# Will this change to a Trainium2 kernel pass its check?

The kernel runs 3 model parts in a row (pe, gru, lumina) on the 8 cores of one Trainium2 chip. It is written with Tile and Bass and kept as a source tree under src/, which a build step joins into one file. The check builds it, runs it in the instruction-level simulator with the race detector on, and compares the outputs with a reference. The source before the change passes.

## The change

~~~diff
--- a/src/common/softmax.py
+++ b/src/common/softmax.py
@@ -1,19 +1,17 @@
 from src.common.names import ACT, AXIS, P
 class Pass:
     def __init__(self, banks):
-        self.banks, self.count, self.written, self.read, self.before = banks, 0, {}, {}, None
+        self.banks, self.count, self.written, self.read = banks, 0, {}, {}
     def take(self, k):
         u = self.count
         self.count += 1
-        if u == 0 and self.before:
-            k.pe.after(*self.before)
         if u >= len(self.banks):
             k.pe.after(*self.read[u - len(self.banks)])
         return u, self.banks[u % len(self.banks)]
 def max_unit(k, ring, q, keys, k0, n, out):
     nc = k.nc
     u, bank = ring.take(k)
-    ps = k.sb.bank(bank, 2)
+    ps = k.sb.bank(bank, -(-n // 512))
     for at in range(0, n, 512):
         m = min(512, n - at)
         inst = nc.tensor.matmul(ps[:, at : at + m], lhsT=q, rhs=keys[:, k0 + at : k0 + at + m], start=True, stop=True)
--- a/src/pe/attention.py
+++ b/src/pe/attention.py
@@ -1,29 +1,39 @@
 from src.common import banks, softmax, tables
 from src.common.names import AXIS, P
 from src.pe.config import CHUNKS, SCALE, TILES
-PIECES = ((0, 640), (640, 640))
-BANKS_MAX, BANKS_SCORE, BANKS_OUT = banks.of("max")[::2], banks.of("score"), banks.of("out")
+PIECES = ((0, 512), (512, 768))
+BANKS_MAX, BANKS_SCORE, BANKS_OUT, BANKS_EARLY = banks.of("max")[::2], banks.of("score"), banks.of("out"), banks.of("tile")
 JOBS = [(j, h) for j in range(len(CHUNKS)) for h in range(2)]
 LEAD = 1
+EARLY = 2
 LATER = (1, 3)
 class State:
-    def __init__(self):
+    def __init__(self, k):
         self.max_ring, self.score_ring = softmax.Pass(BANKS_MAX), softmax.Pass(BANKS_SCORE)
+        self.early_ring = softmax.Pass(BANKS_EARLY)
         self.rows, self.scored, self.weighed, self.inverse, self.divided = {}, {}, {}, {}, {}
-def max_units(k, s, job):
+        self.first, self.maxes = [], []
+        for i, job in enumerate(JOBS):
+            first, second, finish = max_units(k, self, job, self.early_ring if i < EARLY else self.max_ring)
+            (self.first if i < EARLY else self.maxes).extend(first)
+            self.maxes += [*second, finish]
+    def early(self, k, count):
+        for _ in range(count):
+            self.first.pop(0)()
+def max_units(k, s, job, ring):
     sb, nc = k.sb, k.nc
     j, h = job
     _, _, t0, n, _, _ = CHUNKS[j]
     tiles = n // P
     def unit(t, i):
         k0, width = PIECES[i]
-        softmax.max_unit(k, s.max_ring, sb.pe_qa[:, h, t0 + t * P : t0 + (t + 1) * P], sb.pe_ka[:, h], k0, width, sb.pe_m2[:, h, t, i : i + 1])
+        softmax.max_unit(k, (ring, s.max_ring)[i], sb.pe_qa[:, h, t0 + t * P : t0 + (t + 1) * P], sb.pe_ka[:, h], k0, width, sb.pe_m2[:, h, t, i : i + 1])
     def finish():
         m = sb.pe_m1[:, h, 0:tiles]
         k.dve.after(*s.max_ring.read[s.max_ring.count - 1])
         mark = k.dve.mark(nc.vector.reduce_max(out=m, in_=sb.pe_m2[:, h, 0:tiles], axis=AXIS.X))
         s.rows[job] = softmax.max_rows(k, m, mark, tiles, s.max_ring, sb.pe_qa[64:65, h, t0 : t0 + n], k.dve)
-    return [lambda t=t, i=i: unit(t, i) for i in range(2) for t in range(tiles)] + [finish]
+    return [lambda t=t: unit(t, 0) for t in range(tiles)], [lambda t=t: unit(t, 1) for t in range(tiles)], finish
 def units_of(job):
     tiles = 512 // CHUNKS[job[0]][3]
     return [(job, t, tiles) for t in range(0, TILES, tiles)]
@@ -64,27 +74,22 @@
         k.pool.after(k.dve, s.divided[job])
         k.x.scatter(f"mix{j}", sb.pe_mixall[:, :, own : own + each], sb.pe_mix[:, :, own : own + each])
 def begin(k, p, n):
-    s = State()
-    s.maxes = [call for job in JOBS for call in max_units(k, s, job)]
-    for t in (0, 1):
-        p.turns[t, 1].hold(k.pe)
-    p.turns[0, 0].hold(k.pe)
+    for which in range(2):
+        p.turns[0, which].hold(k.pe)
     k.pe.after(k.pool, p.blank)
     k.pe.after(k.act, n.copied[TILES - 1])
-    early, s.max_ring = s.max_ring, softmax.Pass(BANKS_MAX[:1])
-    for _ in range(4):
-        s.maxes.pop(0)()
-    early.before, s.max_ring = s.max_ring.read[3], early
-    return s
+    return State(k)
 def run(k, p, s):
-    p.turns[2, 1].hold(k.pe)
+    for i in (1, 2):
+        p.turns[i, 1].hold(k.pe)
     for which in range(2):
         k.pe.after(k.act, p.raw[2, which])
+    k.pe.after(*s.early_ring.read[s.early_ring.count - 1])
     tables.use(k, tables.ATTENTION)
     maxes = s.maxes
     units = [unit for job in JOBS for unit in units_of(job)]
     later = {}
-    for _ in range(9 - 4):
+    for _ in range(5):
         maxes.pop(0)()
     p.rest()
     for _ in range(LEAD):
--- a/src/pe/first.py
+++ b/src/pe/first.py
@@ -36,8 +36,8 @@
         self.make = self.angles.spread(self.k, [(sb.pe_angn[:, a, c[0] : c[0] + c[1]], by_block(out, c)) for a, out in enumerate((sb.pe_cosT, sb.pe_sinT))])
     def table(self, i):
         self.tables[i] = self.make()
-    def rotate(self, i, which, bank=None):
-        project.turn(self.k, self.p, i, CHUNKS[i], self.tables[i], which, bank)
+    def rotate(self, i, which, bank=None, line=None):
+        project.turn(self.k, self.p, i, CHUNKS[i], self.tables[i], which, line or self.k.act, bank)
 def run(k, loads):
     f = First(k, loads)
     f.p.blank = blank(k)
@@ -49,51 +49,55 @@
         f.turn(t)
         f.stats(t + 2)
     f.scale(3)
-    f.fold()
     f.turn(3)
     f.stats(5)
     f.scale(4)
+    f.fold()
+    f.spread(0)
+    f.turn(4)
+    f.scale(5)
+    f.stats(6)
     f.ready(0)
     f.product(0, 1)
-    f.turn(4)
+    f.turn(5)
+    f.table(0)
     f.product(0, 0)
-    f.stats(6)
-    f.scale(5)
-    f.turn(5)
-    f.value_product(0)
     f.stats(7)
+    f.spread(1)
     f.scale(6)
     f.turn(6)
-    f.spread(0)
     f.stats(8)
     f.scale(7)
     f.turn(7)
-    f.table(0)
+    f.value_product(0)
+    f.table(1)
     f.stats(9)
-    f.spread(1)
+    f.spread(2)
     f.scale(8)
+    f.turn(8)
     f.ready(1)
     f.product(1, 1)
-    f.turn(8)
     f.scale(9)
+    f.turn(9)
+    f.rotate(0, 1)
+    f.rotate(0, 0, line=k.dve)
+    f.values(0)
     f.product(1, 0)
-    f.rotate(0, 1)
-    f.turn(9)
-    f.rotate(0, 0)
-    f.values(0)
-    f.value_product(1)
-    f.table(1)
-    f.spread(2)
+    f.table(2)
     f.rotate(1, 1)
+    s = attention.begin(k, f.p, f.n)
+    s.early(k, 2)
     f.ready(2)
     f.product(2, 1)
-    s = attention.begin(k, f.p, f.n)
+    s.early(k, 2)
+    f.rotate(2, 1)
     f.product(2, 0)
-    f.table(2)
+    s.early(k, 2)
+    f.value_product(1)
+    s.early(k, 2)
     f.rotate(1, 0)
     f.values(1)
     f.value_product(2)
-    f.rotate(2, 1)
     p = f.p
     k.norms, p.last, p.angles = f.n, f.marks[2], f.tables[2]
     def rest():
--- a/src/pe/layer.py
+++ b/src/pe/layer.py
@@ -17,7 +17,7 @@
     loads = Loads(k)
     load.x_tiles(k, loads.x)
     consts.load(k, loads.consts)
-    load.projection_weights(k, loads.qkv)
+    load.projection_weights(k, loads.qkv, loads.x[0])
     vectors.load_early(k, loads.early)
     load.angles(k, loads.angles)
     vectors.load_late(k, loads.late)
--- a/src/pe/load.py
+++ b/src/pe/load.py
@@ -13,7 +13,8 @@
     mine = x[bass.ds(k.pid, 1)]
     batch.load(nc.sync, sb.pe_xo[:, 0], mine[0:1, 0:8].squeeze(0))
     batch.load(nc.sync, sb.pe_xo[0:32, 1], mine[0:1, 8:10].squeeze(0))
-def projection_weights(k, batch):
+def projection_weights(k, batch, first):
+    first.done(k.act)
     for i, name in enumerate(("pe_w_q", "pe_w_k", "pe_w_v")):
         batch.load(k.nc.scalar, k.sb.w_qkv[:, i], k.ins[name][:, :].rearrange("(p k) n -> p k n", k=8))
 def output_weights(k):
--- a/src/pe/project.py
+++ b/src/pe/project.py
@@ -50,7 +50,7 @@
             at = t0 + t * P
             inst = nc.tensor.matmul(ps[:, t * P : (t + 1) * P], lhsT=sb.pe_hT[:, c, at : at + P], rhs=sb.w_qkv[:, 2, c], start=(c == 0), stop=(c == KC - 1))
     return k.pe.mark(inst)
-def turn(k, s, i, chunk, tables, which, bank=None):
+def turn(k, s, i, chunk, tables, which, line, bank=None):
     sb = k.sb
     _, _, t0, n, _, _ = chunk
     cols, dst = slice(t0, t0 + n), (sb.pe_qa, sb.pe_ka)[which]
@@ -59,7 +59,7 @@
     mark = rope.products(k, sb.pe_qb[:, i % 2, which, 0:n], (k.act, s.raw[i, which]), sb.pe_cosT[:, cols], sb.pe_sinT[:, cols], t1, t2, before.turned if before else None)
     if before:
         before.hold(k.pe)
-    outs = [(slice(0, 64), dst[0:64, 0, cols], k.act), (slice(64, 128), dst[0:64, 1, cols], k.act)]
+    outs = [(slice(0, 64), dst[0:64, 0, cols], line), (slice(64, 128), dst[0:64, 1, cols], line)]
     s.turns[i, which] = rope.add(k, mark, BANKS_TURN[which] if bank is None else bank, n, t1, t2, outs)
 def values(k, s, i, chunk, mark, bias):
     nc, sb = k.nc, k.sb
~~~

## Review

The diff changes softmax.py, attention.py, first.py, layer.py, load.py and project.py under src/. What does src/pe/first.py hold before the change, in its class and in the order of its calls?

~~~text
$ cat -n src/pe/first.py | sed -n '1,80p'
1	from src.common import banks, rope, tables
2	from src.pe import attention, norm, project
3	from src.pe.config import CHUNKS, TILES, by_block
4	IDLE = {0: 10, 1: 3, 2: 3, 3: 3}
5	def blank(k):
6	    nc, sb = k.nc, k.sb
7	    k.pool.chain(nc.gpsimd.memset(sb.pe_va[:, :, 64:192], 1.0))
8	    k.pool.chain(nc.gpsimd.memset(sb.pe_qa[64:128, :, :], 0.0))
9	    return k.pool.chain(nc.gpsimd.memset(sb.pe_ka[64:128, :, :], 1.0))
10	class First:
11	    def __init__(self, k, loads):
12	        self.k, self.loads, self.n, self.p = k, loads, norm.Norm(), project.Chunks()
13	        self.angles, self.marks, self.tables = rope.Tables(k.sb.pe_angx, project.BANK_SPARE), {}, {}
14	    def stats(self, *tiles):
15	        for t in tiles:
16	            norm.stats(self.k, self.n, t, self.loads.x[t])
17	            norm.rows(self.k, self.n, t)
18	    def scale(self, t):
19	        norm.scale(self.k, self.n, t)
20	    def turn(self, t):
21	        norm.turn(self.k, self.n, t, banks.of("tile"), project.BANK_SPARE, IDLE.get(t, 0))
22	    def fold(self):
23	        self.scaled, self.bias = project.fold(self.k, self.loads.qkv, self.loads.early)
24	    def ready(self, i):
25	        self.k.pe.after(self.k.act, self.n.copied[min(4 * i + 3, TILES - 1)])
26	        self.k.pe.after(self.k.dve, self.scaled)
27	    def product(self, i, which):
28	        project.product(self.k, self.p, i, CHUNKS[i], which)
29	    def value_product(self, i):
30	        self.marks[i] = project.value_product(self.k, self.p, i, CHUNKS[i])
31	    def values(self, i):
32	        project.values(self.k, self.p, i, CHUNKS[i], self.marks[i], self.bias)
33	    def spread(self, i):
34	        sb, c = self.k.sb, CHUNKS[i]
35	        self.loads.angles.done(self.k.pool)
36	        self.make = self.angles.spread(self.k, [(sb.pe_angn[:, a, c[0] : c[0] + c[1]], by_block(out, c)) for a, out in enumerate((sb.pe_cosT, sb.pe_sinT))])
37	    def table(self, i):
38	        self.tables[i] = self.make()
39	    def rotate(self, i, which, bank=None):
40	        project.turn(self.k, self.p, i, CHUNKS[i], self.tables[i], which, bank)
41	def run(k, loads):
42	    f = First(k, loads)
43	    f.p.blank = blank(k)
44	    tables.use(k, tables.GATES)
45	    loads.consts.done(k.pe)
46	    f.stats(0, 1)
47	    for t in range(3):
48	        f.scale(t)
49	        f.turn(t)
50	        f.stats(t + 2)
51	    f.scale(3)
52	    f.fold()
53	    f.turn(3)
54	    f.stats(5)
55	    f.scale(4)
56	    f.ready(0)
57	    f.product(0, 1)
58	    f.turn(4)
59	    f.product(0, 0)
60	    f.stats(6)
61	    f.scale(5)
62	    f.turn(5)
63	    f.value_product(0)
64	    f.stats(7)
65	    f.scale(6)
66	    f.turn(6)
67	    f.spread(0)
68	    f.stats(8)
69	    f.scale(7)
70	    f.turn(7)
71	    f.table(0)
72	    f.stats(9)
73	    f.spread(1)
74	    f.scale(8)
75	    f.ready(1)
76	    f.product(1, 1)
77	    f.turn(8)
78	    f.scale(9)
79	    f.product(1, 0)
80	    f.rotate(0, 1)
~~~

The lines showed class First and the order up to f.rotate(0, 1) at line 80; self.make at line 36 is one slot, so a second spread before table overwrites it. What does src/pe/project.py hold about banks, chunk products, turns and values?

~~~text
$ cat -n src/pe/project.py | sed -n '1,80p'
1	from src.common import banks, rope
2	from src.common.names import ACT, ALU, P
3	from src.pe.config import KC
4	BANK_Q, BANK_K, BANKS_TURN, BANK_V, BANK_SPARE = (banks.of(n) for n in ("q", "k", "pair", "v", "spare"))
5	def fold(k, weights, early):
6	    nc, sb = k.nc, k.sb
7	    weights.done(k.pe)
8	    early.done(k.pe)
9	    ps, pv = sb.bank(BANK_Q), sb.bank(BANK_K)[:, 0:P]
10	    for i in range(2):
11	        for c in range(KC):
12	            nc.tensor.matmul(ps[:, i : i + 1], lhsT=sb.w_qkv[:, i, c], rhs=sb.v_ba[:, c : c + 1], start=(c == 0), stop=False)
13	        inst = nc.tensor.matmul(ps[:, i : i + 1], lhsT=sb.v_bqkv[:, i], rhs=sb.k_ones[0:1, 0:1], start=False, stop=True)
14	    qk = k.pe.mark(inst)
15	    for c in range(KC):
16	        nc.tensor.matmul(pv, lhsT=sb.v_ba[:, c : c + 1].broadcast_to([P, P]), rhs=sb.w_qkv[:, 2, c], start=(c == 0), stop=False)
17	    v = k.pe.mark(nc.tensor.matmul(pv, lhsT=sb.k_ones[0:1, :], rhs=sb.v_bqkv[:, 2], start=False, stop=True))
18	    early.done(k.dve)
19	    gains = k.dve.mark(nc.vector.tensor_copy(sb.v_gaf[:, :], sb.v_ga[:, :]))
20	    k.dve.after(k.pe, qk)
21	    nc.vector.tensor_copy(sb.v_cqk[:, :], ps[:, 0:2])
22	    k.act.after(k.pe, v)
23	    bias = k.act.mark(nc.scalar.copy(sb.pe_cvb[:, :], pv))
24	    k.dve.after(k.pe, v)
25	    k.dve.after(k.dve, gains)
26	    for c in range(KC):
27	        inst = nc.vector.tensor_scalar_mul(sb.w_qkv[:, :, c], sb.w_qkv[:, :, c], sb.v_gaf[:, c : c + 1])
28	    return k.dve.mark(inst), bias
29	class Chunks:
30	    def __init__(self):
31	        self.raw, self.turns, self.values = {}, {}, {}
32	def product(k, s, i, chunk, which):
33	    nc, sb = k.nc, k.sb
34	    _, _, t0, n, _, _ = chunk
35	    ps = sb.bank((BANK_Q, BANK_K)[which])[:, 0:n]
36	    k.pe.after(k.act, s.raw.get((i - 1, which)))
37	    for c in range(KC):
38	        inst = nc.tensor.matmul(ps, lhsT=sb.w_qkv[:, which, c], rhs=sb.pe_hT[:, c, t0 : t0 + n], start=(c == 0), stop=(c == KC - 1))
39	    k.act.after(k.pe, k.pe.mark(inst))
40	    before = s.turns.get((i - 2, which))
41	    k.act.after(k.dve, before.raw if before else None)
42	    s.raw[i, which] = k.act.mark(nc.scalar.activation(out=sb.pe_qb[:, i % 2, which, 0:n], in_=ps, func=ACT.Identity, bias=sb.v_cqk[:, which : which + 1], scale=1.0))
43	def value_product(k, s, i, chunk):
44	    nc, sb = k.nc, k.sb
45	    _, _, t0, n, _, _ = chunk
46	    ps = sb.bank(BANK_V)[:, 0:n]
47	    k.pe.after(k.dve, s.values.get(i - 1))
48	    for t in range(n // P):
49	        for c in range(KC):
50	            at = t0 + t * P
51	            inst = nc.tensor.matmul(ps[:, t * P : (t + 1) * P], lhsT=sb.pe_hT[:, c, at : at + P], rhs=sb.w_qkv[:, 2, c], start=(c == 0), stop=(c == KC - 1))
52	    return k.pe.mark(inst)
53	def turn(k, s, i, chunk, tables, which, bank=None):
54	    sb = k.sb
55	    _, _, t0, n, _, _ = chunk
56	    cols, dst = slice(t0, t0 + n), (sb.pe_qa, sb.pe_ka)[which]
57	    k.dve.after(k.act, tables)
58	    before, t1, t2 = s.turns.get((i - 1, which)), sb.pe_t1[:, which, 0:n], sb.pe_t2[:, which, 0:n]
59	    mark = rope.products(k, sb.pe_qb[:, i % 2, which, 0:n], (k.act, s.raw[i, which]), sb.pe_cosT[:, cols], sb.pe_sinT[:, cols], t1, t2, before.turned if before else None)
60	    if before:
61	        before.hold(k.pe)
62	    outs = [(slice(0, 64), dst[0:64, 0, cols], k.act), (slice(64, 128), dst[0:64, 1, cols], k.act)]
63	    s.turns[i, which] = rope.add(k, mark, BANKS_TURN[which] if bank is None else bank, n, t1, t2, outs)
64	def values(k, s, i, chunk, mark, bias):
65	    nc, sb = k.nc, k.sb
66	    _, _, t0, n, _, _ = chunk
67	    ps = sb.bank(BANK_V)[:, 0:n].rearrange("p (t f) -> p t f", f=P)
68	    a, tiles = t0 // P, n // P
69	    k.dve.after(k.pe, mark)
70	    k.dve.after(k.act, bias)
71	    for h, at in ((0, 0), (1, 192)):
72	        add = sb.pe_cvb[:, 64 * h : 64 * h + 64].unsqueeze(1).broadcast_to([P, tiles, 64])
73	        inst = nc.vector.tensor_tensor(out=sb.pe_va[:, a : a + tiles, at : at + 64], in0=ps[:, :, 64 * h : 64 * h + 64], in1=add, op=ALU.add)
74	    s.values[i] = k.dve.mark(inst)
~~~

The lines of src/pe/first.py up to 80 were printed and the call order after the change, up to def rest, can be rebuilt from the diff. What does src/pe/attention.py hold about the rings, the banks and the waits in begin?

~~~text
$ cat -n src/pe/attention.py | sed -n '1,80p'
1	from src.common import banks, softmax, tables
2	from src.common.names import AXIS, P
3	from src.pe.config import CHUNKS, SCALE, TILES
4	PIECES = ((0, 640), (640, 640))
5	BANKS_MAX, BANKS_SCORE, BANKS_OUT = banks.of("max")[::2], banks.of("score"), banks.of("out")
6	JOBS = [(j, h) for j in range(len(CHUNKS)) for h in range(2)]
7	LEAD = 1
8	LATER = (1, 3)
9	class State:
10	    def __init__(self):
11	        self.max_ring, self.score_ring = softmax.Pass(BANKS_MAX), softmax.Pass(BANKS_SCORE)
12	        self.rows, self.scored, self.weighed, self.inverse, self.divided = {}, {}, {}, {}, {}
13	def max_units(k, s, job):
14	    sb, nc = k.sb, k.nc
15	    j, h = job
16	    _, _, t0, n, _, _ = CHUNKS[j]
17	    tiles = n // P
18	    def unit(t, i):
19	        k0, width = PIECES[i]
20	        softmax.max_unit(k, s.max_ring, sb.pe_qa[:, h, t0 + t * P : t0 + (t + 1) * P], sb.pe_ka[:, h], k0, width, sb.pe_m2[:, h, t, i : i + 1])
21	    def finish():
22	        m = sb.pe_m1[:, h, 0:tiles]
23	        k.dve.after(*s.max_ring.read[s.max_ring.count - 1])
24	        mark = k.dve.mark(nc.vector.reduce_max(out=m, in_=sb.pe_m2[:, h, 0:tiles], axis=AXIS.X))
25	        s.rows[job] = softmax.max_rows(k, m, mark, tiles, s.max_ring, sb.pe_qa[64:65, h, t0 : t0 + n], k.dve)
26	    return [lambda t=t, i=i: unit(t, i) for i in range(2) for t in range(tiles)] + [finish]
27	def units_of(job):
28	    tiles = 512 // CHUNKS[job[0]][3]
29	    return [(job, t, tiles) for t in range(0, TILES, tiles)]
30	def score(k, s, job, t, tiles):
31	    sb, (j, h) = k.sb, job
32	    _, _, t0, n, _, _ = CHUNKS[j]
33	    probs = (sb.pe_PT0, sb.pe_PT1)[h]
34	    if t == 0:
35	        k.pe.after(k.dve, s.rows[job])
36	    free = (k.pe, s.weighed.get((j - 1, h, t + tiles - 1)))
37	    keys = [sb.pe_ka[:, h, u * P : (u + 1) * P] for u in range(t, t + tiles)]
38	    s.scored[job, t] = softmax.score_unit(k, s.score_ring, sb.pe_qa[:, h, t0 : t0 + n], keys, n, SCALE, probs[:, t : t + tiles, 0:n], free)
39	def value(k, s, job, t, tiles):
40	    sb, (j, h) = k.sb, job
41	    n = CHUNKS[j][3]
42	    probs = (sb.pe_PT0, sb.pe_PT1)[h]
43	    if t == 0:
44	        k.pe.after(k.dve, s.divided.get((j - 1, h)))
45	    for u in range(t, t + tiles):
46	        s.weighed[j, h, u] = softmax.value_unit(k, sb.bank(BANKS_OUT[h])[:, 0:n], sb.pe_va[:, u, h * P : h * P + P], probs[:, u, 0:n], s.scored[job, t], u == 0, u == TILES - 1)
47	def invert(k, s, job):
48	    sb, (j, h) = k.sb, job
49	    n = CHUNKS[j][3]
50	    mine, sums = softmax.halves(h == 1)
51	    k.act.after(k.pe, s.weighed[j, h, TILES - 1])
52	    k.act.after(k.dve, s.divided.get((j - 1, h)))
53	    k.act.chain(softmax.log(k, sb.pe_ln[mine, 0:n], sb.bank(BANKS_OUT[h])[sums, 0:n]))
54	    s.inverse[job] = k.act.mark(softmax.inverse(k, sb.pe_rl[mine, 0:n], sb.pe_ln[mine, 0:n]))
55	def divide(k, s, job):
56	    sb, (j, h) = k.sb, job
57	    _, _, _, n, each, own = CHUNKS[j]
58	    mine = softmax.halves(h == 1)[0]
59	    src = sb.bank(BANKS_OUT[h])[mine, 0:n].rearrange("p (c w) -> p c w", w=each)
60	    rec = sb.pe_rl[mine, 0:n].rearrange("p (c w) -> p c w", w=each)
61	    k.dve.after(k.act, s.inverse[job])
62	    s.divided[job] = k.dve.mark(k.nc.vector.tensor_mul(sb.pe_mix[mine, :, own : own + each], src, rec))
63	    if h == 1:
64	        k.pool.after(k.dve, s.divided[job])
65	        k.x.scatter(f"mix{j}", sb.pe_mixall[:, :, own : own + each], sb.pe_mix[:, :, own : own + each])
66	def begin(k, p, n):
67	    s = State()
68	    s.maxes = [call for job in JOBS for call in max_units(k, s, job)]
69	    for t in (0, 1):
70	        p.turns[t, 1].hold(k.pe)
71	    p.turns[0, 0].hold(k.pe)
72	    k.pe.after(k.pool, p.blank)
73	    k.pe.after(k.act, n.copied[TILES - 1])
74	    early, s.max_ring = s.max_ring, softmax.Pass(BANKS_MAX[:1])
75	    for _ in range(4):
76	        s.maxes.pop(0)()
77	    early.before, s.max_ring = s.max_ring.read[3], early
78	    return s
79	def run(k, p, s):
80	    p.turns[2, 1].hold(k.pe)
~~~

Lines 66 to 80 showed the begin function that the change rewrites; begin waits turns 0 and 1 of keys, turn 0 of queries, blank and copied. What does src/common/softmax.py do with ring.take, sb.bank widths, marks, and the max_rows function?

~~~text
$ cat -n src/common/softmax.py | sed -n '1,80p'
1	from src.common.names import ACT, AXIS, P
2	class Pass:
3	    def __init__(self, banks):
4	        self.banks, self.count, self.written, self.read, self.before = banks, 0, {}, {}, None
5	    def take(self, k):
6	        u = self.count
7	        self.count += 1
8	        if u == 0 and self.before:
9	            k.pe.after(*self.before)
10	        if u >= len(self.banks):
11	            k.pe.after(*self.read[u - len(self.banks)])
12	        return u, self.banks[u % len(self.banks)]
13	def max_unit(k, ring, q, keys, k0, n, out):
14	    nc = k.nc
15	    u, bank = ring.take(k)
16	    ps = k.sb.bank(bank, 2)
17	    for at in range(0, n, 512):
18	        m = min(512, n - at)
19	        inst = nc.tensor.matmul(ps[:, at : at + m], lhsT=q, rhs=keys[:, k0 + at : k0 + at + m], start=True, stop=True)
20	    ring.written[u] = k.pe.mark(inst)
21	    k.dve.after(k.pe, ring.written[u])
22	    ring.read[u] = (k.dve, k.dve.mark(nc.vector.reduce_max(out=out, in_=ps[:, 0:n], axis=AXIS.X)))
23	def max_rows(k, m, mark, count, ring, q_row, copier):
24	    nc = k.nc
25	    u, bank = ring.take(k)
26	    ps = k.sb.bank(bank)[64:65, 0 : count * P]
27	    k.pe.after(k.dve, mark)
28	    for i in range(count):
29	        inst = nc.tensor.matmul(ps[:, i * P : (i + 1) * P], lhsT=m[:, i : i + 1], rhs=k.sb.k_minus[:, :], start=True, stop=True)
30	    ring.written[u] = k.pe.mark(inst)
31	    copier.after(k.pe, ring.written[u])
32	    copy = nc.scalar.copy if copier is k.act else nc.vector.tensor_copy
33	    ring.read[u] = (copier, copier.mark(copy(q_row, ps)))
34	    return ring.read[u][1]
35	def score_unit(k, ring, q, keys, n, scale, probs, probs_free):
36	    nc = k.nc
37	    u, bank = ring.take(k)
38	    ps = k.sb.bank(bank)[:, 0 : len(keys) * n].rearrange("p (t n) -> p t n", n=n)
39	    for t, tile in enumerate(keys):
40	        inst = nc.tensor.matmul(ps[:, t], lhsT=tile, rhs=q, start=True, stop=True)
41	    ring.written[u] = k.pe.mark(inst)
42	    k.act.after(k.pe, ring.written[u])
43	    k.act.after(*probs_free)
44	    ring.read[u] = (k.act, k.act.mark(nc.scalar.activation(out=probs, in_=ps, func=ACT.Exp, scale=scale)))
45	    return ring.read[u][1]
46	def value_unit(k, out, values, probs, probs_mark, first, last):
47	    k.pe.after(k.act, probs_mark)
48	    return k.pe.mark(k.nc.tensor.matmul(out, lhsT=values, rhs=probs, start=first, stop=last))
49	def halves(odd):
50	    return (slice(64, 128), slice(0, 64)) if odd else (slice(0, 64), slice(64, 128))
51	def log(k, out, sums):
52	    return k.nc.scalar.activation(out=out, in_=sums, func=ACT.Ln)
53	def inverse(k, out, logs):
54	    return k.nc.scalar.activation(out=out, in_=logs, func=ACT.Exp, scale=-1.0)
~~~

The banks are taken by name through banks.of, and the change adds the name tile to the attention phase. Which lines of src/common hold class and function definitions?

~~~text
$ grep -rnE '^class |^def |    def |^[A-Z_]+ = |of\(' src/common
src/common/stages.py:1:STAGES = ("start", "qkv", "att", "wo", "up", "down", "gru", "gru_out", "l_in", "l_qkv", "l_att", "l_wo", "l_ff", "l_down", "end")
src/common/norm.py:2:def affine(k, line, out, x, scale, shift):
src/common/norm.py:6:def sums(k, parts, bank, n):
src/common/norm.py:12:def root(k, bank, n, mark, width, eps, ln, rstd):
src/common/norm.py:19:def feature_norm(k, x, x_mark, parts, c, sq, ln, rstd, chunks, n, width, eps, banks, out, gain, bias, idle=None):
src/common/norm.py:46:def short_norm(k, x_mark, x, xb, c, sq, ln, rstd, chunks, n, width, eps, banks, out, gain, bias, idle, follow):
src/common/warm.py:1:def warm(k, bank, count):
src/common/arena.py:4:BANK = 512
src/common/arena.py:5:WIDTH = {BF: 2, F32: 4}
src/common/arena.py:6:def row_bytes(shape, dtype):
src/common/arena.py:11:def clash(a, b):
src/common/arena.py:16:class Arena:
src/common/arena.py:17:    def __init__(self, nc, rows):
src/common/arena.py:28:    def whole(self, names):
src/common/arena.py:31:    def bank(self, first, count=1):
src/common/arena.py:33:    def bank_bf(self, first, count=1):
src/common/sections.py:3:def passage(k, name, uses, rows=(), sends=()):
src/common/banks.py:2:ROWS = (
src/common/banks.py:51:def checked(rows):
src/common/banks.py:59:TABLE = checked(ROWS)
src/common/banks.py:60:def of(name):
src/common/lines.py:1:class Line:
src/common/lines.py:2:    def __init__(self, tc, engine, name):
src/common/lines.py:7:    def mark(self, inst):
src/common/lines.py:11:    def chain(self, inst):
src/common/lines.py:15:    def after(self, line, value):
src/common/lines.py:19:class Batch:
src/common/lines.py:20:    def __init__(self, tc, name):
src/common/lines.py:22:    def load(self, engine, out, in_):
src/common/lines.py:26:    def done(self, line):
src/common/stream.py:1:LANES = 6
src/common/stream.py:2:class Stream:
src/common/stream.py:3:    def __init__(self, tc, sp):
src/common/stream.py:8:    def push(self, key, out, in_, free=(), most=LANES):
src/common/stream.py:17:    def pieces(self, key, parts, free=(), most=LANES):
src/common/stream.py:21:    def wait(self, line, key):
src/common/stream.py:25:    def arrived(self, line, i):
src/common/tables.py:1:ATTENTION = "natural_log_exp_and_others"
src/common/tables.py:2:GELU = "gelu_apprx_tanh_and_others"
src/common/tables.py:3:GATES = "sigmoid_and_others"
(96 lines in all)
~~~

src/common/banks.py has the bank table. Which banks do max, score, out, tile, q, k, pair, v and spare occupy?

~~~text
$ cat -n src/common/banks.py | sed -n '1,64p'
1	from src.common.stages import STAGES
2	ROWS = (
3	    ("tile", (0, 1), "start", "qkv", ()),
4	    ("q", (2,), "start", "qkv", ()),
5	    ("k", (3,), "start", "qkv", ()),
6	    ("pair", (4, 5), "start", "qkv", ()),
7	    ("v", (6,), "start", "qkv", ()),
8	    ("spare", (7,), "start", "qkv", ()),
9	    ("max", (0, 1, 2, 3), "qkv", "att", ("tile", "q", "k")),
10	    ("score", (4, 5), "att", "att", ()),
11	    ("out", (6, 7), "att", "att", ()),
12	    ("own", (2, 3), "wo", "wo", ()),
13	    ("wo", (0, 1, 2, 3), "wo", "wo", ("own",)),
14	    ("norm", (4, 5), "wo", "wo", ()),
15	    ("mod", (7,), "wo", "up", ()),
16	    ("warm_wo", (6,), "wo", "wo", ()),
17	    ("up", (0, 1, 2, 3, 6, 7, 4, 5), "up", "up", ("mod",)),
18	    ("down", (0, 1, 2, 3), "down", "down", ()),
19	    ("rows0", (4, 7), "gru_out", "gru_out", ()),
20	    ("gate_rx", (0, 1), "gru", "gru", ()),
21	    ("gate_z", (2, 3), "gru", "gru", ()),
22	    ("gate_h", (4,), "gru", "gru", ()),
23	    ("state", (5, 6), "down", "gru", ()),
24	    ("warm_gru", (7,), "gru", "gru", ()),
25	    ("shift", (7, 3), "gru", "gru", ("gate_z", "warm_gru")),
26	    ("angles", (1,), "gru", "gru", ("gate_rx",)),
27	    ("late", (1, 3), "gru", "gru_out", ("gate_rx", "gate_z", "shift", "angles")),
28	    ("norm_x", (0, 2), "gru_out", "l_in", ()),
29	    ("rows1_late", (5,), "gru_out", "l_in", ()),
30	    ("warm_in", (3,), "l_in", "l_in", ()),
31	    ("pack", (0, 1, 2), "l_qkv", "l_qkv", ()),
32	    ("mean", (3, 4, 5), "l_qkv", "l_qkv", ()),
33	    ("l_v", (6, 7), "l_qkv", "l_qkv", ()),
34	    ("l_score", (0, 1, 2), "l_att", "l_att", ()),
35	    ("l_max", (3, 4, 5), "l_att", "l_att", ()),
36	    ("l_out", (3, 4, 5), "l_att", "l_att", ("l_max",)),
37	    ("l_row", (6, 7), "l_att", "l_att", ()),
38	    ("warm_att", (7,), "l_att", "l_att", ("l_row",)),
39	    ("early", (7,), "l_att", "l_att", ("l_row", "warm_att")),
40	    ("part", (0, 1, 2, 6), "l_wo", "l_wo", ()),
41	    ("sum", (7, 0), "l_wo", "l_wo", ("part",)),
42	    ("rows1_early", (2,), "l_wo", "l_wo", ("part",)),
43	    ("l_norm", (3, 4), "l_wo", "l_wo", ()),
44	    ("warm_wo2", (5,), "l_wo", "l_wo", ()),
45	    ("gate", (0, 2), "l_ff", "l_ff", ()),
46	    ("gated", (1, 6), "l_ff", "l_ff", ()),
47	    ("part2", (3, 4, 5, 7), "l_down", "l_down", ()),
48	    ("sum2", (0, 6), "l_down", "l_down", ()),
49	    ("rows2", (1, 2), "l_down", "l_down", ()),
50	)
51	def checked(rows):
52	    stage, table = STAGES.index, {}
53	    for i, (name, banks, first, last, _) in enumerate(rows):
54	        for other, others, a, b, _ in rows[:i]:
55	            meet = stage(first) <= stage(b) and stage(a) <= stage(last) and set(banks) & set(others)
56	            assert not meet or other in rows[i][4], (other, name)
57	        table[name] = banks
58	    return table
59	TABLE = checked(ROWS)
60	def of(name):
61	    banks = TABLE[name]
62	    return banks[0] if len(banks) == 1 else banks
~~~

src/common/lines.py holds the semaphores of Line and Batch. How do mark, chain and after count and wait, also with the value None, and what does Batch.done do?

~~~text
$ cat -n src/common/lines.py | sed -n '1,40p'
1	class Line:
2	    def __init__(self, tc, engine, name):
3	        self.e, self.name = engine, name
4	        self.sem = tc.alloc_semaphore(f"line_{name}")
5	        self.n = 0
6	        self.seen = {}
7	    def mark(self, inst):
8	        inst.then_inc(self.sem, 1)
9	        self.n += 1
10	        return self.n
11	    def chain(self, inst):
12	        value = self.mark(inst)
13	        self.after(self, value)
14	        return value
15	    def after(self, line, value):
16	        if value and self.seen.get(line.name, 0) < value:
17	            self.e.wait_ge(line.sem, value)
18	            self.seen[line.name] = value
19	class Batch:
20	    def __init__(self, tc, name):
21	        self.name, self.sem, self.n = name, tc.alloc_semaphore(f"batch_{name}"), 0
22	    def load(self, engine, out, in_):
23	        engine.dma_start(out=out, in_=in_).then_inc(self.sem, 16)
24	        self.n += 16
25	        return self
26	    def done(self, line):
27	        if line.seen.get(self.name, 0) < self.n:
28	            line.e.wait_ge(self.sem, self.n)
29	            line.seen[self.name] = self.n
~~~

project.turn calls rope.products and rope.add with the outs list whose line the change makes variable. What do spread, make, products, add and hold do in src/common/rope.py?

~~~text
$ cat -n src/common/rope.py | sed -n '1,80p'
1	from src.common.names import P
2	class Tables:
3	    def __init__(self, wide, bank):
4	        self.wide, self.bank, self.turned, self.copied = wide, bank, 0, 0
5	    def add(self, k, jobs):
6	        self.spread(k, jobs)()
7	    def spread(self, k, jobs):
8	        nc, sb = k.nc, k.sb
9	        k.pool.after(k.pe, self.turned)
10	        for i, (angles, _) in enumerate(jobs):
11	            n = angles.shape[1]
12	            for h in range(2):
13	                src = angles.unsqueeze(3).broadcast_to([P, n, 32, 2])
14	                spread = k.pool.mark(nc.gpsimd.tensor_copy(self.wide[:, 4 * i : 4 * i + n, h], src))
15	        return lambda: self.turn(k, jobs, spread)
16	    def turn(self, k, jobs, spread):
17	        nc, sb = k.nc, k.sb
18	        k.pe.after(k.pool, spread)
19	        k.pe.after(k.act, self.copied)
20	        ps = sb.bank_bf(self.bank)
21	        for i, (angles, _) in enumerate(jobs):
22	            for t in range(angles.shape[1]):
23	                src = self.wide[:, 4 * i + t].rearrange("p h i two -> p (h i two)")
24	                inst = nc.tensor.transpose(ps[:, (4 * i + t) * P : (4 * i + t + 1) * P], src, sb.k_ident[:, :])
25	        self.turned = k.pe.mark(inst)
26	        k.act.after(k.pe, self.turned)
27	        for i, (angles, out) in enumerate(jobs):
28	            cols = ps[:, 4 * i * P : (4 * i + angles.shape[1]) * P]
29	            self.copied = k.act.mark(nc.scalar.copy(out, cols.rearrange("p (t c b) -> p t c b", c=8, b=16)))
30	        return self.copied
31	class Turn:
32	    def __init__(self, raw, turned, read):
33	        self.raw, self.turned, self.read = raw, turned, read
34	    def hold(self, line):
35	        for pair in self.read:
36	            line.after(*pair)
37	def products(k, raw, raw_mark, cos, sin, t1, t2, free):
38	    k.dve.after(*raw_mark)
39	    k.dve.after(k.pe, free)
40	    k.nc.vector.tensor_mul(t1, raw, cos)
41	    return k.dve.mark(k.nc.vector.tensor_mul(t2, raw, sin))
42	def add(k, mark, bank, n, t1, t2, outs):
43	    nc, sb = k.nc, k.sb
44	    ps = sb.bank(bank)[:, 0:n]
45	    k.pe.after(k.dve, mark)
46	    nc.tensor.matmul(ps, lhsT=sb.k_ident[:, :], rhs=t1, start=True, stop=False)
47	    turned = k.pe.mark(nc.tensor.matmul(ps, lhsT=sb.k_turn[:, :], rhs=t2, start=False, stop=True))
48	    read = []
49	    for rows, dst, line in outs:
50	        line.after(k.pe, turned)
51	        read.append((line, line.mark((nc.scalar.copy if line is k.act else nc.vector.tensor_copy)(dst, ps[rows]))))
52	    return Turn(mark, turned, read)
~~~

The order of scale, turn, stats and fold is altered in src/pe/first.py. Which banks and waits do stats, rows, scale and turn of src/pe/norm.py use?

~~~text
$ cat -n src/pe/norm.py | sed -n '1,80p'
1	from src.common import consts
2	from src.common.warm import warm
3	from src.common.names import ALU
4	from src.pe.config import CHUNKS, EPS, KC
5	class Norm:
6	    def __init__(self):
7	        self.stats, self.roots, self.rows, self.turned, self.copied = {}, {}, {}, {}, {}
8	def stats(k, s, t, x_batch):
9	    nc, sb, slot = k.nc, k.sb, t % 3
10	    x = sb.pe_x[:, t]
11	    x_batch.done(k.dve)
12	    nc.vector.bn_stats(sb.v_st[:, slot, 0], x[:, 0:512])
13	    m = k.dve.mark(nc.vector.bn_stats(sb.v_st[:, slot, 1], x[:, 512:1024]))
14	    k.dve.after(k.dve, m)
15	    s.stats[t] = k.dve.mark(nc.vector.bn_aggr(sb.v_mv[:, slot], sb.v_st[:, slot].rearrange("p a b -> p (a b)")))
16	def rows(k, s, t):
17	    nc, sb, slot = k.nc, k.sb, t % 3
18	    rs = sb.v_rs[:, slot : slot + 1]
19	    k.pool.after(k.dve, s.stats[t])
20	    k.pool.chain(nc.gpsimd.tensor_scalar_add(rs, sb.v_mv[:, slot, 1:2], EPS))
21	    s.roots[t] = k.pool.mark(consts.inverse_root(k, rs, 1))
22	def scale(k, s, t):
23	    nc, sb, slot = k.nc, k.sb, t % 3
24	    k.dve.after(k.pool, s.roots[t])
25	    k.dve.after(k.dve, s.stats[t])
26	    k.dve.after(k.pe, s.turned.get(t - 4))
27	    s.rows[t] = k.dve.mark(
28	        nc.vector.tensor_scalar(out=sb.pe_hn[:, t % 4], in0=sb.pe_x[:, t], scalar1=sb.v_mv[:, slot, 0:1], scalar2=sb.v_rs[:, slot : slot + 1], op0=ALU.subtract, op1=ALU.mult)
29	    )
30	def turn(k, s, t, banks, spare, idle):
31	    nc, sb, bank = k.nc, k.sb, banks[t % 2]
32	    ps = sb.bank_bf(bank).rearrange("p (k t) -> p k t", k=KC)
33	    warm(k, spare, idle)
34	    k.pe.after(k.dve, s.rows[t])
35	    k.pe.after(k.act, s.copied.get(t - 2))
36	    for c in range(KC):
37	        inst = nc.tensor.transpose(ps[:, c], sb.pe_hn[:, t % 4, c:1024:KC], sb.k_ident[:, :])
38	    s.turned[t] = k.pe.mark(inst)
39	    first, blocks, at, n, _, _ = CHUNKS[min(t // 4, 2)]
40	    dst = sb.pe_hT[:, :, at : at + n].rearrange("p k (c i b) -> p k i c b", c=8, i=blocks)[:, :, t - first]
41	    k.act.after(k.pe, s.turned[t])
42	    s.copied[t] = k.act.mark(nc.scalar.copy(dst, ps.rearrange("p k (c b) -> p k c b", b=16)))
~~~

Those lines opened a main hazard: fold reads bank 3 on ACT (pe_cvb copy, project.py line 23) and the change calls turn(3) before fold, so copied[3] no longer follows it. Further hazards: tile banks 0 and 1, banks 2 and 3 in max_ring, pe_m2 placement, a DVE copy across partitions. The change also adds first.done(k.act) ahead of the projection weights in src/pe/load.py. Which batches and DMA queues does that file use, and which engine issues each?

~~~text
$ cat -n src/pe/load.py | sed -n '1,60p'
1	from concourse import bass
2	from src.pe.config import TILES
3	from src.pe.plan import DN_HEAD
4	def x_tiles(k, batches):
5	    for t in range(TILES):
6	        batches[t].load(k.nc.sync, k.sb.pe_x[:, t], k.ins["pe_x"][t * 128 : (t + 1) * 128, :])
7	def angles(k, batch):
8	    for i, name in enumerate(("pe_cos", "pe_sin")):
9	        batch.load(k.nc.sync, k.sb.pe_angn[:, i], k.ins[name][:, :].rearrange("(t p) d -> p t d", p=128))
10	def own_rows(k, batch):
11	    nc, sb = k.nc, k.sb
12	    x = k.ins["pe_x"][:, :].rearrange("(i c b) d -> c i b d", c=8, b=16)
13	    mine = x[bass.ds(k.pid, 1)]
14	    batch.load(nc.sync, sb.pe_xo[:, 0], mine[0:1, 0:8].squeeze(0))
15	    batch.load(nc.sync, sb.pe_xo[0:32, 1], mine[0:1, 8:10].squeeze(0))
16	def projection_weights(k, batch):
17	    for i, name in enumerate(("pe_w_q", "pe_w_k", "pe_w_v")):
18	        batch.load(k.nc.scalar, k.sb.w_qkv[:, i], k.ins[name][:, :].rearrange("(p k) n -> p k n", k=8))
19	def output_weights(k):
20	    src = k.ins["pe_w_o"][:, :].rearrange("(k p) n -> p k n", p=128)
21	    return [(f"w_o{i}", k.sb.w_o[:, 4 * i : 4 * i + 4], src[:, 4 * i : 4 * i + 4]) for i in range(2)]
22	def up_weights(k):
23	    src = k.ins["pe_w_up"][:, :].rearrange("(k p) (g n) -> p g k n", p=128, n=512)
24	    return [(f"w_up{g}", k.sb.w_up[:, g], src[:, g]) for g in range(8)]
25	def down_weights(k):
26	    src = k.ins["pe_w_down"][:, :].rearrange("(j p) n -> p j n", p=128)
27	    head = DN_HEAD // 4
28	    out = [(f"w_dn{g}", k.sb.w_dn[:, 4 * g : 4 * g + 4], src[:, 4 * g : 4 * g + 4]) for g in range(head)]
29	    for g in range(head, 8):
30	        at = 4 * g - DN_HEAD
31	        out.append((f"w_dn{g}", k.sb.w_dn_tail[:, at : at + 4], src[:, 4 * g : 4 * g + 4]))
32	    return out
~~~

If Tile ordered these raw tensors itself, a missing wait would not fire. Which lines of src/ open a Tile context or a critical section, and how are engines and lines made there?

~~~text
$ grep -rnE 'TileContext|tile_critical|critical|Line\(|tc\.|\.order|passage' src
src/main.py:13:        self.tc, self.nc, self.ins, self.outs = tc, tc.nc, ins, outs
src/main.py:14:        self.pid = tc.nc.partition_id()
src/main.py:15:        nc = tc.nc
src/main.py:16:        self.pe, self.act, self.dve = Line(tc, nc.tensor, "pe"), Line(tc, nc.scalar, "act"), Line(tc, nc.vector, "dve")
src/main.py:17:        self.pool, self.sp = Line(tc, nc.gpsimd, "pool"), Line(tc, nc.sync, "sp")
src/main.py:21:        self.sb = Arena(tc.nc, [*consts.ROWS, *vectors.ROWS, *pe_plan.ROWS, *gru_plan.ROWS, *lumina_plan.ROWS])
src/schedule.py:4:from src.common.sections import passage
src/schedule.py:14:    with k.tc.manual_schedule(engines={mybir.EngineType.SP}):
src/schedule.py:19:    with passage(k, "trunk", plan.trunk_use(sb.rows), (), (y0, y1)):
src/schedule.py:43:    with passage(k, "heads", plan.HEADS_USE):
src/schedule.py:49:    with passage(k, "middle", plan.MIDDLE_USE, (y0, y1)):
src/schedule.py:58:    with passage(k, "tail", plan.TAIL_USE, (y2,)):
src/common/sections.py:3:def passage(k, name, uses, rows=(), sends=()):
src/common/sections.py:4:    fin = k.tc.alloc_semaphore(f"fin_{name}")
src/common/sections.py:8:    with k.tc.tile_critical(name=name, done=done):
src/common/lines.py:4:        self.sem = tc.alloc_semaphore(f"line_{name}")
src/common/lines.py:21:        self.name, self.sem, self.n = name, tc.alloc_semaphore(f"batch_{name}"), 0
src/common/stream.py:5:        self.sems = [tc.alloc_semaphore(f"stream_{i}") for i in range(LANES)]
src/common/results.py:6:        self.got = k.tc.alloc_semaphore(f"got_{name}")
src/common/exchange.py:4:        self.left, self.sent = tc.alloc_semaphore("exchange_left"), 0
src/common/exchange.py:9:        sem = self.tc.alloc_semaphore(f"came_{key}")
~~~

The pe_m2 placement is still open; src/pe/plan.py, which src/pe/load.py imports, has the placed rows. Which rows lie around pe_m2?

~~~text
$ cat -n src/pe/plan.py | sed -n '1,50p'
1	from src.common.names import BF, F32, P
2	W_QKV, W_O, W_UP, W_DN, A0 = 4096, 10240, 26624, 92160, 157696
3	X_TILES = W_DN + 45056
4	DN_HEAD = 16
5	ROWS = (
6	    ("w_qkv", W_QKV, (P, 3, 8, P), BF, "start", "qkv"),
7	    ("w_o", W_O, (P, 8, 1024), BF, "start", "wo"),
8	    ("w_up", W_UP, (P, 8, 8, 512), BF, "start", "up"),
9	    ("w_dn", W_DN, (P, DN_HEAD, 1024), BF, "start", "down"),
10	    ("w_dn_tail", W_DN + DN_HEAD * 2048, (P, 32 - DN_HEAD, 1024), BF, "att", "down"),
11	    ("pe_x", X_TILES, (P, 10, 1024), BF, "start", "qkv"),
12	    ("pe_hT", A0, (P, 8, 1280), BF, "start", "qkv"),
13	    ("pe_hn", W_DN + 32768, (P, 4, 1024), BF, "start", "qkv"),
14	    ("pe_qb", A0 + 20736, (P, 2, 2, 512), BF, "start", "qkv"),
15	    ("pe_t1", A0 + 26624, (P, 2, 512), BF, "start", "qkv"),
16	    ("pe_t2", W_DN + 40960, (P, 2, 512), BF, "start", "qkv"),
17	    ("pe_cvb", A0 + 28672, (P, P), F32, "start", "qkv"),
18	    ("pe_qa", A0 + 29184, (P, 2, 1280), BF, "start", "att"),
19	    ("pe_ka", A0 + 34304, (P, 2, 1280), BF, "start", "att"),
20	    ("pe_va", A0 + 39424, (P, 10, 256), BF, "start", "att"),
21	    ("pe_cosT", A0 + 44544, (P, 1280), BF, "start", "qkv"),
22	    ("pe_sinT", A0 + 47104, (P, 1280), BF, "start", "qkv"),
23	    ("pe_mixall", A0 + 49664, (P, 8, 160), BF, "start", "wo"),
24	    ("v_bqkv", A0 + 53504, (1, 3, P), BF, "start", "qkv"),
25	    ("pe_angn", A0 + 52224, (P, 2, 10, 32), BF, "start", "qkv"),
26	    ("pe_angx", W_DN + 43008, (P, 8, 2, 32, 2), BF, "start", "qkv"),
27	    ("pe_PT0", A0, (P, 10, 512), BF, "att", "att"),
28	    ("pe_PT1", A0 + 10240, (P, 10, 512), BF, "att", "att"),
29	    ("pe_m2", A0 + 20480, (P, 2, 4, 2), F32, "att", "att"),
30	    ("pe_m1", A0 + 20608, (P, 2, 4), BF, "att", "att"),
31	    ("pe_ln", A0 + 20672, (P, 512), F32, "att", "att"),
32	    ("pe_rl", A0 + 22720, (P, 512), F32, "att", "att"),
33	    ("pe_mix", A0 + 24768, (P, 8, 160), BF, "att", "wo"),
34	    ("pe_xo", A0 + 44544, (P, 2, 1024), BF, "att", "att"),
35	    ("pe_xT", A0 + 52224, (P, 8, 160), BF, "att", "wo"),
36	    ("pe_x2", A0, (P, 8, 160), F32, "wo", "down"),
37	    ("pe_x2b", A0 + 5120, (P, 8, 160), BF, "wo", "wo"),
38	    ("pe_c", A0 + 7680, (P, 8, 160), F32, "wo", "wo"),
39	    ("pe_sq", A0 + 12800, (P, 8, 160), BF, "wo", "wo"),
40	    ("pe_h2", A0 + 15360, (P, 8, 160), BF, "wo", "up"),
41	    ("pe_rstd", A0 + 17920, (P, 2, 160), F32, "wo", "wo"),
42	    ("pe_hid", A0 + 29184, (P, 32, 160), BF, "up", "down"),
43	    ("pe_y0", A0 + 19200, (P, 8, 160), BF, "down", "l_att"),
44	    ("pe_y0n", A0 + 21760, (P, 2, 1024), BF, "down", "l_qkv"),
45	)
~~~

pe_m2 lies in a gap after pe_hT (8*1280*2 = 20480 bytes). src/schedule.py opens four passages, and passage in src/common/sections.py opens a tile_critical section. Does the run report PE against ACT on bank 3?

## Verdict

1. In src/pe/first.py the change moves fold behind turn(3). project.fold (lines 9, 17, 22, 23) fills columns 0 to 127 of bank 3 (BANK_K) on PE; ACT copies them to pe_cvb.
2. product(0, 1) overwrites bank 3 on PE. Before, fold preceded turn(3), so the ACT mark copied[3], awaited in ready(0) (first.py line 25), followed the bias mark and covered it.
3. Now copied[3] precedes the bias mark. PE then waits in turn(4) for rows[4] and copied[2] (norm.py lines 34, 35), and in ready(0) for copied[3] and scaled. The scaled chain on DVE (project.py lines 20 to 28) waits for PE and DVE, not ACT; raw.get((-1, 1)) is None. Nothing orders the copy before product(0, 1). This likely fires.
4. Early maxima: banks 0 and 1 are covered by copied[9]; banks 0 to 3 in run by the early_ring wait and raw[2, which]. pe_m2 starts at A0 + 20480, where pe_hT ends (8*1280*2 bytes), below pe_qb at A0 + 20736: closed.
5. Tables: spread and table alternate, so self.make is not lost. Query turn 0 on DVE is held through Turn.read pairs in begin and rotate(1, 0): closed.
6. DVE copying across partitions stayed open and weighs less. The ACT wait for x[0] has its load issued on sync: no cycle.
7. Step 3 weighs most: a PSUM race.

Forecast: data race.

## The check

~~~text
tile_stack_pe_gru_lumina.py: 47 modules, 2040 lines
E   concourse.bass_interp.WorkerRaceCondition: Worker process crashed during simulation: 1 (exit code 1), 2 (exit code 1), 3 (exit code 1), 4 (exit code 1), 5 (exit code 1), 6 (exit code 1), 7 (exit code 1), 8 (exit code 1)
E   Worker 1 raised bass_rust.PsumBankConflict: PSUM bank conflict (core 0): PE WRITE(psum_banks) and the earlier Activation READ(psum_banks) both use PSUM bank 3, partitions 0-31, and nothing orders them: the earlier instruction is Activation instruction #15 and engine PE is only synchronized with Activation instructions through #14. Two engines may not access one 2048-byte PSUM bank within the same 32-partition quadrant at the same time, reads included and whether or not their bytes overlap (here partitions 0-127 on Activation and 0-127 on PE): the bank is one single-ported RAM per partition and the hardware does not arbitrate. On trn2 the NEFF runs to completion and NRT reports TRAINIUM_NC_ERROR_TYPE_PSUM_COLLISION (NRT_EXEC_COMPLETED_WITH_ERR, code 1004), a colliding read can return corrupted data and a colliding Activation or DVE write is mostly dropped; measured for every pairing of a PE write, an Activation read or write and a DVE read or write in one block, clean across quadrants and across banks. Order the two with a semaphore wait, or put them on different banks. (neuron-cc
E   Prior Instruction I-479 : ACT TensorCopy wait:S[line_pe]>=6 out=[dt.float32@timed_kernel/pe_cvb_128_set:[[128, 128], [1, 128]]] in=[dt.float32@psum_banks_set+1536:[[4096, 128], [1, 128]]]  update:S[line_act]++1 layer=timed_kernel
E   Current Instruction I-520 :  PE Matmult wait:S[line_dve]>=19 out=[dt.float32@psum_banks_set+1536:[[4096, 128], [1, 512]]] in=[dt.bfloat16@timed_kernel/pe_hT_123_set:[[10240, 128], [1, 512]], dt.bfloat16@timed_kernel/w_qkv_117_set+1024:[[3072, 128], [1, 128]]] start_tensor_calc=True stop_tensor_calc=False tile_size=(128, 128) tile_position=(0, 0)  layer=timed_kernel
E   Prior READ AP: PhysicalAccessPattern(ap=[[4096, 128], [1, 128]], offset=1536, dtype=dt.float32, dynamic_ap_info=None, memref='psum_banks', memsetref='psum_banks_set', shape_register=None, bass_ap=None)
E   Current WRITE AP: PhysicalAccessPattern(ap=[[4096, 128], [1, 512]], offset=1536, dtype=dt.float32, dynamic_ap_info=None, memref='psum_banks', memsetref='psum_banks_set', shape_register=None, bass_ap=None)
E   Prior Instruction Traceback:
E     File "test_sim_stack_pe_gru_lumina.py", line 1161, in test_tile_stack_pe_gru_lumina
E       _rtest()
E     File "test_sim_stack_pe_gru_lumina.py", line 867, in test_tile_stack_pe_gru_lumina
E       _ret = tile_stack_pe_gru_lumina_kernel(tc, ins, outs)
E     File "src/main.py:36, in tile_stack_pe_gru_lumina_kernel
E       schedule__run(k)
E     File "src/schedule.py:15, in schedule__run
E       schedule__stages(k)
E     File "src/schedule.py:20, in schedule__stages
E       y, entry, angles = pe_layer__run(k)
E     File "src/pe/layer.py:31, in pe_layer__run
E       projected, s = pe_first__run(k, loads)
E     File "src/pe/first.py:55, in pe_first__run
E       f.fold()
E     File "src/pe/first.py:23, in fold
E       self.scaled, self.bias = pe_project__fold(self.k, self.loads.qkv, self.loads.early)
E     File "src/pe/project.py:23, in pe_project__fold
E       bias = k.act.mark(nc.scalar.copy(sb.pe_cvb[:, :], pv))
E   Current Instruction Traceback:
E     File "test_sim_stack_pe_gru_lumina.py", line 1161, in test_tile_stack_pe_gru_lumina
E       _rtest()
E     File "test_sim_stack_pe_gru_lumina.py", line 867, in test_tile_stack_pe_gru_lumina
E       _ret = tile_stack_pe_gru_lumina_kernel(tc, ins, outs)
E     File "src/main.py:36, in tile_stack_pe_gru_lumina_kernel
E       schedule__run(k)
E     File "src/schedule.py:15, in schedule__run
E       schedule__stages(k)
E     File "src/schedule.py:20, in schedule__stages
E       y, entry, angles = pe_layer__run(k)
E     File "src/pe/layer.py:31, in pe_layer__run
E       projected, s = pe_first__run(k, loads)
E     File "src/pe/first.py:61, in pe_first__run
E       f.product(0, 1)
...
E       pe_project__product(self.k, self.p, i, pe_config__CHUNKS[i], which)
E     File "src/pe/project.py:38, in pe_project__product
E       inst = nc.tensor.matmul(ps, lhsT=sb.w_qkv[:, which, c], rhs=sb.pe_hT[:, c, t0 : t0 + n], start=(c == 0), stop=(c == pe_config__KC - 1))
E   (The other workers' errors are in this exception's `raised`, and on stderr.)
1 failed
~~~

## Finding the cause

The message names PE at product(0, 1) against ACT instruction 15, the bias copy, with PE synchronised only through 14; that is the bank 3 race predicted. Where in the changed src/pe/first.py are fold, ready, scaled and bias, so that one wait can be added?

~~~text
$ grep -rnE 'scaled|bias|ready|fold|turn\(3\)|product\(' src/pe/first.py
22:    def fold(self):
23:        self.scaled, self.bias = project.fold(self.k, self.loads.qkv, self.loads.early)
24:    def ready(self, i):
26:        self.k.pe.after(self.k.dve, self.scaled)
27:    def product(self, i, which):
28:        project.product(self.k, self.p, i, CHUNKS[i], which)
29:    def value_product(self, i):
30:        self.marks[i] = project.value_product(self.k, self.p, i, CHUNKS[i])
32:        project.values(self.k, self.p, i, CHUNKS[i], self.marks[i], self.bias)
52:    f.turn(3)
55:    f.fold()
60:    f.ready(0)
61:    f.product(0, 1)
64:    f.product(0, 0)
72:    f.value_product(0)
78:    f.ready(1)
79:    f.product(1, 1)
85:    f.product(1, 0)
90:    f.ready(2)
91:    f.product(2, 1)
94:    f.product(2, 0)
96:    f.value_product(1)
100:    f.value_product(2)
~~~

In the changed src/pe/first.py fold stands at line 55, after turn(3) at line 52, and self.bias holds the ACT mark that ready at lines 24 to 26 does not await. The patch adds that wait in ready. Does the check pass with it, or does it name a further conflict?

PsumBankConflict on bank 3: PE writes it in product(0, 1) (src/pe/first.py line 61, src/pe/project.py line 38) while the ACT copy of pv into pe_cvb (project.py line 23, ACT instruction 15) is not ordered before it; PE is synchronised with ACT only through instruction 14. The change moved f.fold() from before f.turn(3) to line 55, after f.turn(3) at line 52. ready(0) waits for the ACT mark copied[3]. Before the change that mark came after the bias mark and so covered the copy; now it comes before. The wait for scaled on DVE carries no ACT count later than copied[3]. The missing wait for self.bias belongs in ready.

~~~diff
--- a/src/pe/first.py
+++ b/src/pe/first.py
@@ -23,6 +23,7 @@
         self.scaled, self.bias = project.fold(self.k, self.loads.qkv, self.loads.early)
     def ready(self, i):
         self.k.pe.after(self.k.act, self.n.copied[min(4 * i + 3, TILES - 1)])
+        self.k.pe.after(self.k.act, self.bias)
         self.k.pe.after(self.k.dve, self.scaled)
     def product(self, i, which):
         project.product(self.k, self.p, i, CHUNKS[i], which)
~~~

The conflict on bank 3 between product(0, 1) and the bias copy should disappear, since PE then waits for the bias mark on ACT. The bias copy waits only for PE matmuls issued earlier, so no cycle arises. The check likely passes.

~~~text
tile_stack_pe_gru_lumina.py: 47 modules, 2041 lines
Relative error of output 0 in the simulator: 2.944e-03
Relative error of output 1 in the simulator: 4.073e-03
Relative error of output 2 in the simulator: 4.554e-03
1 passed
~~~

## Why

In src/pe/project.py, fold leaves pv in PSUM bank 3, and ACT copies it to pe_cvb (line 23). In src/pe/first.py, product(0, 1) then overwrites that bank on PE. ready(0) made PE wait on line_act for copied[3]. Before the change, fold preceded turn(3), so that mark came after the copy's; the change put fold after turn(3), so copied[3] came first. The wait for scaled on DVE carried no later ACT count. The run raised PsumBankConflict: the copy was ACT instruction #15, and PE was synchronized only through #14. Adding a PE wait for self.bias in ready, with nothing else altered, passed.

In these runs, PE's overwrite of bank 3 was ordered after the ACT copy when PE awaited the copy's own mark or a later ACT mark, and unordered when the latest ACT mark awaited preceded the copy.

Read before the verdict: src/pe/first.py:1-80, src/pe/project.py:1-80, src/pe/attention.py:1-80, src/common/softmax.py:1-80, src/common/banks.py:1-64, src/common/lines.py:1-40, src/common/rope.py:1-80, src/pe/norm.py:1-80, src/pe/load.py:1-60, src/pe/plan.py:1-50.
